# Will this change to a Trainium2 kernel pass its check?

The kernel runs 3 model parts in a row (f5, fnetb, gmlpl) on the 8 cores of one Trainium2 chip. It is written with Tile and Bass and kept as a source tree under src/, which a build step joins into one file. The check builds it, runs it in the instruction-level simulator with the race detector on, and compares the outputs with a reference. The source before the change passes.

## The change

~~~diff
--- a/src/common/split.py
+++ b/src/common/split.py
@@ -47,12 +47,12 @@
             last.append(self.free[i])
         return last
     def partial(self, s, parts, zT, w, width, tokens):
-        half = width // 2
-        s.need("pe", *tokens)
+        half, tokens = width // 2, [None] * (3 - len(tokens)) + tokens
         for q in range(2):
             for n in range(2):
                 ps, i = self.bank(s)
                 for c in range(3):
+                    s.need("pe", tokens[c])
                     mm = packed.full(self.nc, ps[:, 0:half], zT[:, c, 128 * q:128 * q + 128], w(c, half * n, half), c == 0, c == 2)
                 engine = ("dve", "act")[n]
                 s.need(engine, s.mark("pe", mm))
--- a/src/f5/layer.py
+++ b/src/f5/layer.py
@@ -88,7 +88,7 @@
     def spread(group, which, name, bank):
         gates[group.name].append(modulation.spread(env, rest, group, which, name, bank))
     warm(env, 7, 6)
-    late = block.run(env, C.LATE, got["late"], w["own_late"], gates["late"], columns, w, (0, 1, 2, 3, 3, 7), 2, 6,
+    late = block.run(env, C.LATE, got["late"], w["own_late"], gates["late"], columns, w, (0, 1, 2, 3, 3, 7), 2, 4,
                      lambda: spread(C.LATE, 5, "gate_f", 5))
     early = block.run(env, C.EARLY, got["early"], w["own_early"], gates["early"], columns, w, (4, 5, 6, 6, 6, 0), 4, 3)
     next(late)
--- a/src/fnetb/mixing.py
+++ b/src/fnetb/mixing.py
@@ -3,17 +3,28 @@
 from src.common.warm import warm
 from src.fnetb import config as C
 HALVES = ((0, 1, 2, 6, 7, 8), (3, 4, 5, 9, 10, 11))
-def products(env, sub, every, tiles, own):
-    nc, w, ident = env.nc, env.w, env.consts.ident
-    uT, ps = env.sb(f"uT{sub}", [128, 6, 128]), [env.ps(f"u_ps{sub}{i}", i, (128, 3, 128)) for i in range(2)]
-    out, ready = env.ps(f"y_ps{sub}", 2), []
-    with Section(env, f"mixing{sub}", [uT, *ps, out, w["ct"], w["cd"], w["sd"], own, *tiles, "ident"]) as s:
+def begin(env, sub, every, tile):
+    ps, ct = [env.ps(f"u_ps{sub}{i}", i, (128, 3, 128)) for i in range(2)], env.w["ct"]
+    with Section(env, f"mixing{sub}_1", [*ps, ct, tile]) as s:
         for half in range(2):
             for j in range(3):
                 f = 128 * (3 * half + j)
-                for slot in range(4):
+                for slot in (2, 3):
+                    mm = env.nc.tensor.matmul(ps[half][:, j, :], every(slot)[:, f:f + 128], ct[:, slot].rearrange("p h i -> p (h i)"), start=slot == 2, stop=False)
+        s.mark("pe", mm)
+    return ps
+def products(env, sub, every, tiles, own, begun=None):
+    nc, w, ident = env.nc, env.w, env.consts.ident
+    uT, ps = env.sb(f"uT{sub}", [128, 6, 128]), begun or [env.ps(f"u_ps{sub}{i}", i, (128, 3, 128)) for i in range(2)]
+    out, ready = env.ps(f"y_ps{sub}", 2), []
+    with Section(env, f"mixing{sub}", [uT, *ps, out, w["ct"], w["cd"], w["sd"], own, *(tiles[1:] if begun else tiles), "ident"]) as s:
+        for half in range(2):
+            for j in range(3):
+                f = 128 * (3 * half + j)
+                slots = (0, 1) if begun else (2, 3, 0, 1)
+                for slot in slots:
                     angles = w["ct"][:, slot].rearrange("p h i -> p (h i)")
-                    mm = nc.tensor.matmul(ps[half][:, j, :], every(slot)[:, f:f + 128], angles, start=slot == 0, stop=slot == 3)
+                    mm = nc.tensor.matmul(ps[half][:, j, :], every(slot)[:, f:f + 128], angles, start=slot == 2, stop=slot == 1)
             engine, copy = (("act", nc.scalar.copy), ("dve", nc.vector.tensor_copy))[half]
             s.need(engine, s.mark("pe", mm))
             ready.append(s.mark(engine, copy(uT[:, 3 * half:3 * half + 3, :], ps[half][:])))
@@ -25,8 +36,8 @@
                                        extra=residual if half else None, opens=not half, closes=bool(half))
         s.mark("pe", mm)
     return out
-def run(env, sub, every, tiles, own):
-    ps, w = products(env, sub, every, tiles, own), env.w
+def run(env, sub, every, tiles, own, begun=None):
+    ps, w = products(env, sub, every, tiles, own, begun), env.w
     norm = norms.Norm(env, f"ln_a{sub}", 2, C.EPS, 3, 6, 2)
     norm.measure(ps[:, 0:C.W])
     norm.root()
--- a/src/gmlpl/layer.py
+++ b/src/gmlpl/layer.py
@@ -23,8 +23,8 @@
         b.inner(s, gateT, lambda k, col, width: wgate[:, k, col:col + width], 6, folded.columns, [])
     yield
     env.enter("gm_mix")
-    zT = spatial.run(env, side, got, gateT, *w["pos"], w["g_s"], w["b_s"])
-    got = leave.send(env, ex, zT, w["gm_out"][0])
+    norm, mixed = spatial.run(env, side, got, *w["pos"], w["g_s"], w["b_s"])
+    got = leave.send(env, ex, norm, mixed, w["pos"][0], gateT, w["gm_out"][0])
     yield
     leave.finish(env, ex, got, w["gm_out"][1], y1)
 
--- a/src/gmlpl/leave.py
+++ b/src/gmlpl/leave.py
@@ -1,12 +1,13 @@
 from src.common import split
 from src.common.section import Section
-from src.gmlpl import config as C
+from src.gmlpl import config as C, spatial
 from src.gmlpl.enter import residual
-def send(env, ex, zT, wout):
+def send(env, ex, norm, mixed, wposT, gateT, wout):
     b, parts = split.Split(env, "gm2", 0, (0, 1, 2, 6)), split.parts_of(env, "gm2", C.D)
+    zT = env.sb("zT", [128, 3, C.T])
     b.open_banks()
-    with Section(env, "leave", [zT, wout]) as s:
-        b.partial(s, parts, zT, wout, C.D, [])
+    with Section(env, "leave", [zT, norm, *mixed, wposT, gateT, wout]) as s:
+        b.partial(s, parts, zT, wout, C.D, spatial.gated(env, s, zT, norm, mixed, wposT, gateT))
     return ex.scatter_parts("gm_got", parts)
 def finish(env, ex, got, bout, y1):
     banks = [env.ps(f"y2_ps{i}", 3 + i) for i in range(2)]
--- a/src/gmlpl/spatial.py
+++ b/src/gmlpl/spatial.py
@@ -31,7 +31,7 @@
         b.free[i] = s.mark("dve", nc.vector.tensor_copy(row[:], ps[0:12, 0:128]))
         s.ready(b.free[i], row)
     return side, row
-def run(env, side, got, gateT, wposT, bpos, g_s, b_s):
+def run(env, side, got, wposT, bpos, g_s, b_s):
     nc, k = env.nc, env.consts
     mixed = [env.ps(f"mixed_ps{c}", 3 + c) for c in range(3)]
     for c, ps in enumerate(mixed):
@@ -54,10 +54,13 @@
         nc.vector.scalar_tensor_tensor(tmp[:, q, :], side[:, q, :], mv[:, q, 0:1], g_s[:], ALU.subtract, ALU.mult)
     for q in range(2):
         nc.vector.tensor_scalar(norm[:, q, :], tmp[:, q, :], root[:, q:q + 1], None, ALU.mult)
-    zT = env.sb("zT", [128, 3, C.T])
+    return norm, mixed
+def gated(env, s, zT, norm, mixed, wposT, gateT):
+    tokens = []
     for c, ps in enumerate(mixed):
         for q in range(2):
-            nc.tensor.matmul(ps[:, 0:C.T], norm[:, q, 128 * c:128 * c + 128], wposT[:, q, :], start=False, stop=q == 1)
-        nc.vector.tensor_tensor(zT[:, c, :], ps[:, 0:C.T], gateT[:, c, :], ALU.mult)
-    return zT
+            mm = env.nc.tensor.matmul(ps[:, 0:C.T], norm[:, q, 128 * c:128 * c + 128], wposT[:, q, :], start=False, stop=q == 1)
+        s.need("dve", s.mark("pe", mm))
+        tokens.append(s.mark("dve", env.nc.vector.tensor_tensor(zT[:, c, :], ps[:, 0:C.T], gateT[:, c, :], ALU.mult)))
+    return tokens
 
--- a/src/schedule.py
+++ b/src/schedule.py
@@ -32,11 +32,12 @@
                 early = run_to_end(early)
                 env.w["folded"] = gmlpl_tables.Folded(env, 1)
                 env.w["folded"].fold("side", env.w["gm_side"][0])
-                warm(env, 7)
+                begun = mixing.begin(env, 1, x[0], x[1][0])
+                warm(env, 6)
             with round_of(env, {**f5_config.REST_BUFFERS, **fnetb_config.LAST_BUFFERS, **gmlpl_config.BUFFERS}) as ex:
                 fnetb.resume(env, x[1], "fn1_mix")
                 f5.store_late(env, every)
-                tail(env, ex, mixing.run(env, 1, *x), late, early)
+                tail(env, ex, mixing.run(env, 1, *x, begun), late, early)
 def tail(env, ex, x1, late, early):
     env.enter("fn1_ffn")
     hot, cold = fnetb.last(env, ex, 1, x1, (0, 1, 2, 3, 4)), fnetb.last(env, ex, 0, x1, (5, 6, 0, 1, 5))
~~~

## Review

Nothing has been printed yet except the change. The change splits waits in Split.partial, moves the gate product into the section "leave", and starts fnetb's mixing early. What does src/common/split.py hold, and who orders its banks?

~~~text
$ cat -n src/common/split.py | sed -n '1,80p'
1	from src.common import packed
2	from src.common.env import ACT, BF
3	from src.common.section import Section
4	from src.common.warm import fill
5	T = 256
6	class Split:
7	    def __init__(self, env, tag, n_blocks, banks):
8	        self.env, self.nc, self.tag, self.n_blocks, self.banks = env, env.nc, tag, n_blocks, banks
9	        self.xT = env.sb(f"{tag}_xT", [128, n_blocks, 2, 128]) if n_blocks else None
10	    def open_banks(self, n=4):
11	        self.ps = [self.env.ps(f"{self.tag}_ps{i}", bank) for i, bank in enumerate(self.banks[:n])]
12	        self.free, self.used = [None] * n, 0
13	    def bank(self, s):
14	        i = self.used % len(self.ps)
15	        self.used += 1
16	        s.touch(self.ps[i])
17	        s.need("pe", self.free[i])
18	        return self.ps[i], i
19	    def turn(self, s, every):
20	        tokens, at = [], 0
21	        for part, engine in enumerate(("dve", "act", "dve")):
22	            n = -(-(self.n_blocks - at) // (3 - part))
23	            ps, i = self.bank(s)
24	            view = ps[:].bitcast(BF)[:, 0:n * 256].rearrange("p (k q t) -> p k q t", k=n, q=2)
25	            for k in range(n):
26	                for q in range(2):
27	                    lo = 128 * (at + k)
28	                    mm = self.nc.tensor.transpose(view[:, k, q, :], every[:, q, lo:lo + 128], self.env.consts.ident[:])
29	            s.need(engine, s.mark("pe", mm))
30	            copy = self.nc.scalar.copy if engine == "act" else self.nc.vector.tensor_copy
31	            self.free[i] = s.mark(engine, copy(self.xT[:, at:at + n], view))
32	            tokens.append(self.free[i])
33	            at += n
34	        return tokens
35	    def inner(self, s, out, w, n_k, bias, tokens, which=range(3), busy=0):
36	        last = []
37	        for c in which:
38	            ps, i = self.bank(s)
39	            if c == which[0]:
40	                fill(self.env, busy, ps)
41	            for k in range(n_k):
42	                if k % 2 == 0:
43	                    s.need("pe", tokens[min(3 * k // n_k, 2)] if tokens else None)
44	                mm = self.nc.tensor.matmul(ps[:, 0:T], w(k, 128 * c, 128), self.xT[:, k].rearrange("p q t -> p (q t)"), start=k == 0, stop=k == n_k - 1)
45	            s.need("act", s.mark("pe", mm))
46	            self.free[i] = s.mark("act", self.nc.scalar.activation(out[:, c, :], ps[:, 0:T], ACT.Gelu_apprx_tanh, bias=bias[:, c:c + 1]))
47	            last.append(self.free[i])
48	        return last
49	    def partial(self, s, parts, zT, w, width, tokens):
50	        half = width // 2
51	        s.need("pe", *tokens)
52	        for q in range(2):
53	            for n in range(2):
54	                ps, i = self.bank(s)
55	                for c in range(3):
56	                    mm = packed.full(self.nc, ps[:, 0:half], zT[:, c, 128 * q:128 * q + 128], w(c, half * n, half), c == 0, c == 2)
57	                engine = ("dve", "act")[n]
58	                s.need(engine, s.mark("pe", mm))
59	                copy = self.nc.scalar.copy if n else self.nc.vector.tensor_copy
60	                self.free[i] = s.mark(engine, copy(parts[q][:, half * n:half * n + half], ps[:, 0:half]))
61	                s.ready(self.free[i], parts[q])
62	def block_in_steps(env, tag, every, wup, bup, wdown, width, banks):
63	    b = Split(env, tag, 6, banks)
64	    hidT, parts = env.sb(f"{tag}_hidT", [128, 3, T]), parts_of(env, tag, width)
65	    b.open_banks()
66	    with Section(env, f"{tag}_0", [b.xT, hidT, every, wup, bup, "ident", "zeros"]) as s:
67	        b.inner(s, hidT, wup, 6, bup, b.turn(s, every), range(2), busy=3)
68	    yield
69	    b.open_banks()
70	    with Section(env, f"{tag}_1", [b.xT, hidT, wup, bup, wdown]) as s:
71	        b.partial(s, parts, hidT, wdown, width, b.inner(s, hidT, wup, 6, bup, [], range(2, 3)))
72	    return parts
73	def parts_of(env, tag, width):
74	    return [env.sb(f"{tag}_part{q}", [128, width]) for q in range(2)]
75	def block(env, tag, every, wup, bup, wdown, width, banks):
76	    b = Split(env, tag, 6, banks)
77	    hidT, parts = env.sb(f"{tag}_hidT", [128, 3, T]), parts_of(env, tag, width)
78	    b.open_banks()
79	    with Section(env, tag, [b.xT, hidT, every, wup, bup, wdown, "ident", "zeros"]) as s:
80	        tokens = b.turn(s, every)
~~~

The change's new code relies on Section objects with need, mark and ready. How does src/common/section.py order a section's instructions against Tile and against each other?

~~~text
$ cat -n src/common/section.py | sed -n '1,80p'
1	from src.common.stream import Blocks, Row
2	SETS = 3
3	class Section:
4	    def __init__(self, env, name, tiles):
5	        self.env, self.nc, self.name, self.tiles = env, env.nc, name, []
6	        for tile in tiles:
7	            self.touch(tile)
8	        if not hasattr(env, "section_sems"):
9	            env.section_sems = [{e: env.tc.alloc_semaphore(f"sec{i}_{e}") for e in ("pe", "act", "dve")} for i in range(SETS)]
10	            env.sections = 0
11	        self.sems = env.section_sems[env.sections % SETS]
12	        env.sections += 1
13	        self.engines = {"pe": env.nc.tensor, "act": env.nc.scalar, "dve": env.nc.vector}
14	        self.marked = dict.fromkeys(self.sems, 0)
15	        self.seen = {e: dict.fromkeys(self.sems, 0) for e in self.sems}
16	        self.done = {}
17	    def __enter__(self):
18	        self.guard = self.env.tc.tile_critical(name=self.name, done=self.done)
19	        self.guard.__enter__()
20	        return self
21	    def __exit__(self, *error):
22	        for engine, n in self.marked.items():
23	            if n and not error[0]:
24	                self.done.setdefault((self.sems[engine], n), []).extend(t[:] for t in self.tiles)
25	        return self.guard.__exit__(*error)
26	    def touch(self, used):
27	        if isinstance(used, str):
28	            used = [getattr(self.env.consts, used)]
29	        elif isinstance(used, Row):
30	            used = [used.tile, self.env.consts.ones]
31	        elif isinstance(used, Blocks):
32	            used = used.tiles
33	        else:
34	            used = [used]
35	        self.tiles += [tile for tile in used if all(tile is not t for t in self.tiles)]
36	    def mark(self, engine, instruction):
37	        instruction.then_inc(self.sems[engine], 1)
38	        self.marked[engine] += 1
39	        return engine, self.marked[engine]
40	    def need(self, engine, *tokens):
41	        latest = {}
42	        for token in tokens:
43	            if token is not None:
44	                latest[token[0]] = max(latest.get(token[0], 0), token[1])
45	        for source, value in latest.items():
46	            if self.seen[engine][source] < value:
47	                self.engines[engine].wait_ge(self.sems[source], value)
48	                self.seen[engine][source] = value
49	    def last(self, engine):
50	        return engine, self.marked[engine]
51	    def ready(self, token, *tiles):
52	        tiles = [t for tile in tiles for t in (tile.tiles if isinstance(tile, Blocks) else [tile])]
53	        self.done.setdefault((self.sems[token[0]], token[1]), []).extend(t[:] for t in tiles)
~~~

The change calls mixing.begin before a new round opens in src/schedule.py. What is the order of rounds, tiles and phases in src/schedule.py?

~~~text
$ cat -n src/schedule.py | sed -n '1,80p'
1	from src.common import consts
2	from src.common.arena import Arena
3	from src.common.env import Env
4	from src.common.exchange import round_of
5	from src.common.order import run as run_to_end
6	from src.common.stream import Stream
7	from src.common.warm import warm
8	from src.f5 import config as f5_config, layer as f5
9	from src.fnetb import config as fnetb_config, layer as fnetb, mixing, tables as fnetb_tables
10	from src.gmlpl import config as gmlpl_config, layer as gmlpl, tables as gmlpl_tables
11	STAGES = ["start", "x0", "x1", "f5_mod", "f5_front", "f5_qkv", "f5_att", "f5_sent", "f5_out", "f5_norm", "f5_ffn",
12	          "fn0_mix", "fn0_ffn", "fn0_rest", "f5_early", "fn1_mix", "fn1_ffn", "fn1_early", "gm_in", "gm_mix", "gm_out", "end"]
13	LIMIT = 212800
14	def run(tc, ins, outs):
15	    plan = consts.PLAN + f5_config.PLAN + fnetb_config.PLAN + gmlpl_config.PLAN
16	    with tc.sbuf_pool(name="sbuf", bufs=1) as sbuf, tc.psum_pool(name="psum", bufs=1) as psum:
17	        env = Env(tc, ins, outs, Arena(sbuf, psum, plan, STAGES, LIMIT))
18	        env.stream = Stream(env)
19	        biases, norms = {**f5.BIASES, **fnetb.BIASES, **gmlpl.BIASES}, {**fnetb.NORM_ROWS, **gmlpl.NORM_ROWS}
20	        rows = [("f5_mod", name, lambda env, n=name: env.stream.row(n, env.ins[biases[n]])) for name in biases]
21	        rows += [("f5_qkv", f"row_{name}", lambda env, n=name: env.stream.row(n, env.ins[norms[n]])) for name in norms]
22	        late = [("f5_front", "late consts", lambda env: env.consts.late(env))]
23	        env.loads = f5.HEAD + f5.loads(rows, fnetb.EARLY_LOADS + gmlpl.EARLY_LOADS) + late + fnetb.LOADS + gmlpl.LOADS
24	        with tc.manual_schedule():
25	            with round_of(env, {**f5_config.BUFFERS, **fnetb_config.FIRST_BUFFERS}) as ex:
26	                env.consts = consts.Consts(env, lambda: env.enter("start"))
27	                env.enter("x0")
28	                every, late, early = f5.run(env, ex)
29	                fillers = (lambda: (next(early), fnetb_tables.affine(env, 0, "b", (2, 3)),
30	                                    fnetb_tables.affine(env, 1, "a", (2, 3)), warm(env, 12)), lambda: env.enter("f5_early"))
31	                x = fnetb.first(env, ex, lambda s: every[:, s, :], [every], late, fillers)
32	                early = run_to_end(early)
33	                env.w["folded"] = gmlpl_tables.Folded(env, 1)
34	                env.w["folded"].fold("side", env.w["gm_side"][0])
35	                warm(env, 7)
36	            with round_of(env, {**f5_config.REST_BUFFERS, **fnetb_config.LAST_BUFFERS, **gmlpl_config.BUFFERS}) as ex:
37	                fnetb.resume(env, x[1], "fn1_mix")
38	                f5.store_late(env, every)
39	                tail(env, ex, mixing.run(env, 1, *x), late, early)
40	def tail(env, ex, x1, late, early):
41	    env.enter("fn1_ffn")
42	    hot, cold = fnetb.last(env, ex, 1, x1, (0, 1, 2, 3, 4)), fnetb.last(env, ex, 0, x1, (5, 6, 0, 1, 5))
43	    next(hot)
44	    next(cold)
45	    warm(env, 8)
46	    fnetb_tables.affine(env, 1, "b", (3, 4))
47	    gmlpl_tables.norms(env, (5, 6))
48	    env.w["folded"].fold("gate", env.w["gm_gate"][0])
49	    env.w["folded"].side_bias(*env.w["gm_side"], 3)
50	    warm(env, 4)
51	    env.w["folded"].gate_bias(*env.w["gm_gate"], 4)
52	    warm(env, 5)
53	    next(hot)
54	    next(cold)
55	    y1 = next(hot)
56	    gm = gmlpl.run(env, ex, y1)
57	    next(gm)
58	    next(cold)
59	    warm(env, 13, 4)
60	    f5.send_rest(ex, late, early)
61	    next(gm)
62	    next(hot, None)
63	    next(gm)
64	    f5.store_rest(env, ex)
65	    next(gm)
66	    next(cold)
67	    next(cold, None)
68	    warm(env, 5)
69	    for g in (1, 0):
70	        fnetb.store_set(env, ex, g)
71	    next(gm, None)
~~~

src/schedule.py builds Arena with a plan, a stage list and LIMIT 212800. How does src/common/arena.py place SBUF and PSUM tiles?

~~~text
$ cat -n src/common/arena.py | sed -n '1,80p'
1	import random
2	from concourse import mybir
3	ALIGN = 32
4	BANK = 2048
5	SEEDS = 60
6	def haste(placed, at, size, a, b):
7	    cost = 0
8	    for lo, hi, x, y in placed:
9	        if lo < at + size and at < hi:
10	            gap = a - y if y < a else x - b
11	            cost += {1: 8, 2: 3, 3: 1}.get(gap, 0)
12	    return cost
13	def fit(plan, stages, order, limit):
14	    placed, out, total = [], {}, 0
15	    for i in order:
16	        name, size, first, last = plan[i]
17	        a, b = stages.index(first), stages.index(last)
18	        size, at = -(-size // ALIGN) * ALIGN, 0
19	        for lo, hi, x, y in sorted(placed):
20	            if x <= b and a <= y and lo < at + size and at < hi:
21	                at = hi
22	        if at + size > limit:
23	            return None
24	        total += haste(placed, at, size, a, b)
25	        placed.append((at, at + size, a, b))
26	        out[name] = at
27	    return total, out
28	def solve(plan, stages, limit):
29	    assert len({e[0] for e in plan}) == len(plan), "two entries share a name"
30	    assert all(stages.index(a) <= stages.index(b) for _, _, a, b in plan), "an entry ends before it starts"
31	    fits = []
32	    for seed in range(SEEDS):
33	        rnd = random.Random(seed)
34	        weight = [e[1] * (1 + (0.5 * rnd.random() if seed else 0)) for e in plan]
35	        fits.append(fit(plan, stages, sorted(range(len(plan)), key=lambda i: -weight[i]), limit))
36	    fits = [f for f in fits if f]
37	    assert fits, f"no fit within {limit}; bytes per stage: {peaks(plan, stages)}"
38	    return min(fits, key=lambda f: f[0])[1]
39	def peaks(plan, stages):
40	    return {s: sum(size for _, size, a, b in plan if stages.index(a) <= i <= stages.index(b)) for i, s in enumerate(stages)}
41	class Arena:
42	    def __init__(self, sbuf, psum, plan, stages, limit):
43	        self.sbuf, self.psum = sbuf, psum
44	        self.offsets = solve(plan, stages, limit)
45	        self.sizes = {name: size for name, size, _, _ in plan}
46	    def tile(self, name, shape, dtype):
47	        words = 1
48	        for n in shape[1:]:
49	            words *= n
50	        size = words * mybir.dt.size(dtype)
51	        assert size <= self.sizes[name], f"{name}: {size} bytes, {self.sizes[name]} planned"
52	        return self.sbuf.tile(shape, dtype, name=name, offset=self.offsets[name])
53	    def bank(self, name, first, shape=(128, 512), dtype=mybir.dt.float32):
54	        return self.psum.tile(list(shape), dtype, name=name, offset=first * BANK)
~~~

mixing.begin leaves three accumulations open in each of two banks, closed later by products. What do the documents say about the start flag's effect on the rest of a PSUM bank?

~~~text
$ grep -rnE 'start ?= ?True|start=|accumulat.*(bank|start)|(bank|zero).*accumulat' docs
(library or docs, not printed)
~~~

The grep pointed to docs/trainium-docs/memories/02-psum.md lines 14 and 156 to 173: a start clears the written-bits of the whole bank on the quadrants that its matmul writes, and two groups open at once in one bank and quadrant cannot both use a start. Exactly what happens in the simulator at a start while a group is open?

~~~text
$ cat -n docs/trainium-docs/memories/02-psum.md | sed -n '154,176p'
(library or docs, not printed)
~~~

The PSUM page pointed to a group check in the simulator, which a flag can turn off. src/fnetb/mixing.py issues its products with nc.tensor.matmul and with no argument for the group check. Where in src is skip_group_check set, or the matmul function wrapped?

~~~text
$ grep -rnE 'skip_group|group_check|start=|def matmul|tensor\.matmul ?=' src
src/gmlpl/tables.py:37:                self.nc.tensor.matmul(ps[:, i, k:k + 1], row(128 * k, 128), row.ones(1), start=True, stop=True)
src/gmlpl/tables.py:50:        self.nc.tensor.matmul(ps[:], row.ones(1), row(0, C.MINE), start=True, stop=False)
src/gmlpl/tables.py:52:            self.nc.tensor.matmul(ps[:], self.bias[:, k:k + 1], w(k, 0, C.MINE), start=False, stop=k == 7)
src/gmlpl/tables.py:59:            self.nc.tensor.matmul(ps[:, c:c + 1], row(128 * c, 128), row.ones(1), start=True, stop=False)
src/gmlpl/tables.py:61:                self.nc.tensor.matmul(ps[:, c:c + 1], w(k, 128 * c, 128), self.bias[:, k:k + 1], start=False, stop=k == 7)
src/gmlpl/enter.py:14:            env.nc.tensor.matmul(ps[32 * g:32 * g + 32, lo:lo + size], left, right, start=True, stop=True)
src/gmlpl/spatial.py:38:        nc.tensor.matmul(ps[:, 0:C.T].rearrange("p (q t) -> p q t", q=2), k.ones[0:1, 0:128], bpos, start=True, stop=False)
src/gmlpl/spatial.py:40:            nc.tensor.matmul(ps[:, 0:C.T], b_s[:, 128 * c:128 * c + 128], wposT[:, q, :], start=False, stop=False)
src/gmlpl/spatial.py:60:            nc.tensor.matmul(ps[:, 0:C.T], norm[:, q, 128 * c:128 * c + 128], wposT[:, q, :], start=False, stop=q == 1)
src/common/warm.py:7:        env.nc.tensor.matmul(ps[:, 0:512], env.consts.zeros[:, 0:128], env.consts.zeros[:], start=True, stop=True)
src/common/split.py:44:                mm = self.nc.tensor.matmul(ps[:, 0:T], w(k, 128 * c, 128), self.xT[:, k].rearrange("p q t -> p (q t)"), start=k == 0, stop=k == n_k - 1)
src/common/stream.py:81:        env.nc.tensor.matmul(ps[n * g:n * g + n, 0:width], row.ones(n), row(width * g, width), start=True, stop=True)
src/common/stream.py:87:        env.nc.tensor.matmul(ps[:, c:c + 1], row(128 * c, 128), row.ones(1), start=True, stop=True)
src/common/packed.py:17:                mm = nc.tensor.matmul(out[g * n:(g + 1) * n, lo:lo + size], left, right, start=opens and k == 0, stop=closes and k == len(terms[g]) - 1)
src/common/packed.py:22:        nc.tensor.matmul(ps[g * n:g * n + n, 0:width], bias.ones(n), bias(g * stride + at, width), start=True, stop=False)
src/common/packed.py:25:        mm = nc.tensor.matmul(out[lo:lo + 64], left[:, lo:lo + 64], right, start=start, stop=stop)
src/common/norms.py:15:        self.landed = nc.tensor.matmul(self.ps[:], k.same_row[self.G], apart[:].rearrange("p g s -> p (g s)"), start=True, stop=True)
src/fnetb/mixing.py:16:                    mm = nc.tensor.matmul(ps[half][:, j, :], every(slot)[:, f:f + 128], angles, start=slot == 0, stop=slot == 3)
src/f5/rope.py:33:            nc.tensor.matmul(ps[:, 0:384], rope[0:64, 128 + 128 * i:256 + 128 * i], csT[:, 384 * u:384 * u + 384], start=True, stop=True)
src/f5/attention.py:26:            mm = self.nc.tensor.matmul(ps[:, u, 0:384], self.q[h][:, cols(g, j)], self.k[h][:, 384 * u:384 * u + 384], start=True, stop=True)
src/f5/attention.py:35:            mm = self.nc.tensor.matmul(self.m_ps[:, j, :], self.neg[:, 2 * unit + j:2 * unit + j + 1], self.env.consts.ident[:], start=True, stop=True)
src/f5/attention.py:48:                mm = self.nc.tensor.matmul(self.e_ps[b][:, j, :], self.k[h][:, r], self.q[h][:, tokens], start=True, stop=True)
src/f5/attention.py:57:                mm = self.nc.tensor.matmul(ps[:, j, h, :], self.p[h][:, i, cols(g, j)], self.v[:, i, h, :], start=i == 0, stop=i == 5)
src/f5/qkv.py:21:    nc.tensor.matmul(ps[:], b[0:1, at:at + 128], env.consts.ones[0:1, 0:1], start=True, stop=False)
src/f5/qkv.py:23:        nc.tensor.matmul(ps[:], env.w[f"w{name}"][:, k, :], m0[:, k:k + 1], start=False, stop=k == 7)
src/f5/qkv.py:43:            mm = self.env.nc.tensor.matmul(ps[:, 0:384], self.w[:, k, :], self.xT[u][:, k, :], start=k == 0, stop=k == 7)
src/f5/qkv.py:69:                nc.tensor.matmul(ps[:, at - lo:at - lo + size], w[:, k, :], self.xT[u][:, k, first:first + size], start=k == 0, stop=k == 7)
src/f5/qkv.py:78:        nc.tensor.matmul(out[:, 0:n], self.env.consts.ident[:], parts[0][:, 0:n], start=True, stop=False)
src/f5/qkv.py:79:        nc.tensor.matmul(out[:, 0:n], self.rope[:, 0:128], parts[1][:, 0:n], start=False, stop=True)
src/f5/modulation.py:40:            self.nc.tensor.matmul(out, left(self.which[j // 2]), cut(right(j // 2), j % 2, self.turned), start=start, stop=not start)
src/f5/modulation.py:107:            mm = env.nc.tensor.matmul(ps[g * n:g * n + n, 0:w], env.consts.sum4_b[0:32, j:j + 1].to_broadcast([32, n]), part[:, at:at + w], start=i == 0, stop=i == 1)
~~~

02-psum.md says the simulator raises on a start while another group of that bank and quadrant is open; no src line turns the check off. Whether the build is refused earlier stays open. src/common/section.py passes the name and the done table to tile_critical. Which pages of docs describe tile_critical with done?

~~~text
$ grep -rnE tile_critical docs
(library or docs, not printed)
~~~

Section.done lists tiles under semaphore counts, the final ones and those given to ready, and the change moves the gate product into the section "leave". How does the complete spatial.run look before the change?

~~~text
$ cat -n src/gmlpl/spatial.py | sed -n '1,66p'
1	from src.common import norms, packed
2	from src.common.section import Section
3	from src.common.warm import fill, warm
4	from src.common.env import ACT, ALU, F32
5	from src.gmlpl import config as C
6	def side_columns(env, b, every, wside, bside):
7	    nc, k = env.nc, env.consts
8	    side, st = env.sb("side", [128, 2, C.MINE]), env.fp("side_st", [128, 2, 6])
9	    row = env.fp("side_row", [12, 128])
10	    b.open_banks()
11	    with Section(env, "side", [b.xT, every, side, st, wside, bside, "ident", "ones", "eye", "zeros"]) as s:
12	        tokens, taken = b.turn(s, every), []
13	        banks = [b.bank(s) for q in range(2)]
14	        for ps, i in banks:
15	            for part in range(2):
16	                packed.full(nc, ps[:, 0:C.MINE], k.ones[0:1, 0:128], bside[:, part, :], part == 0, False)
17	        for q, (ps, i) in enumerate(banks):
18	            for j in range(6):
19	                if j % 2 == 0:
20	                    s.need("pe", tokens[j // 2])
21	                mm = packed.full(nc, ps[:, 0:C.MINE], b.xT[:, j, q, :], wside[:, j, :], False, j == 5)
22	            s.need("act", s.mark("pe", mm))
23	            b.free[i] = s.mark("act", nc.scalar.activation(side[:, q, :], ps[:, 0:C.MINE], ACT.Gelu_apprx_tanh))
24	            s.need("dve", b.free[i])
25	            taken.append(s.mark("dve", nc.vector.bn_stats(st[:, q, :], side[:, q, :])))
26	        ps, i = b.bank(s)
27	        fill(env, 4, ps)
28	        s.need("pe", *taken)
29	        mm = nc.tensor.transpose(ps[0:12, 0:128], st[:].rearrange("p q s -> p (q s)"), k.ident_f[:])
30	        s.need("dve", s.mark("pe", mm))
31	        b.free[i] = s.mark("dve", nc.vector.tensor_copy(row[:], ps[0:12, 0:128]))
32	        s.ready(b.free[i], row)
33	    return side, row
34	def run(env, side, got, gateT, wposT, bpos, g_s, b_s):
35	    nc, k = env.nc, env.consts
36	    mixed = [env.ps(f"mixed_ps{c}", 3 + c) for c in range(3)]
37	    for c, ps in enumerate(mixed):
38	        nc.tensor.matmul(ps[:, 0:C.T].rearrange("p (q t) -> p q t", q=2), k.ones[0:1, 0:128], bpos, start=True, stop=False)
39	        for q in range(2):
40	            nc.tensor.matmul(ps[:, 0:C.T], b_s[:, 128 * c:128 * c + 128], wposT[:, q, :], start=False, stop=False)
41	    ps = env.ps("side_back", 6, (128, 8, 2, 6))
42	    nc.tensor.transpose(ps[:].rearrange("p r q s -> p (r q s)"), got[:], k.ident_f[0:96, 0:96])
43	    warm(env, 11)
44	    every = env.sb("side_ev", [128, 2, 8, 6], F32)
45	    nc.vector.tensor_copy(every[:].rearrange("p q r s -> p r q s"), ps[:])
46	    mv = env.sb("side_mv", [128, 2, 2], F32)
47	    for q in range(2):
48	        nc.vector.bn_aggr(mv[:, q, :], every[:, q, :, :].rearrange("p r s -> p (r s)"))
49	    root = env.sb("side_rs", [128, 2], F32)
50	    norms.rstd(env, root[:], mv[:, :, 1], C.EPS)
51	    norm = env.sb("side_n", [128, 2, C.MINE])
52	    tmp = env.sb("side_tmp", [128, 2, C.MINE])
53	    for q in range(2):
54	        nc.vector.scalar_tensor_tensor(tmp[:, q, :], side[:, q, :], mv[:, q, 0:1], g_s[:], ALU.subtract, ALU.mult)
55	    for q in range(2):
56	        nc.vector.tensor_scalar(norm[:, q, :], tmp[:, q, :], root[:, q:q + 1], None, ALU.mult)
57	    zT = env.sb("zT", [128, 3, C.T])
58	    for c, ps in enumerate(mixed):
59	        for q in range(2):
60	            nc.tensor.matmul(ps[:, 0:C.T], norm[:, q, 128 * c:128 * c + 128], wposT[:, q, :], start=False, stop=q == 1)
61	        nc.vector.tensor_tensor(zT[:, c, :], ps[:, 0:C.T], gateT[:, c, :], ALU.mult)
62	    return zT
~~~

The docs grep pointed to docs/trainium-docs/programming-models/02-tile.md for sections and done; the placement of the parts is still open. What do the docs say of a pool tile placed by offset over a tile that is used later?

~~~text
$ grep -rnE 'offset=|overlap.*tile|deadlock.*(tile|slot)|tile.*deadlock' docs/trainium-docs/programming-models/02-tile.md
(library or docs, not printed)
~~~

Partial's callers at src/common/split.py line 71 and src/gmlpl/leave.py line 9 pass one and no tokens. What are the plan entries of gmlpl, with the sizes that the Arena places?

~~~text
$ cat -n src/gmlpl/config.py | sed -n '1,30p'
1	from src.common import norms
2	from src.common.cores import EIGHT
3	from src.common.env import BF, F32
4	from src.common.stream import Blocks
5	T, D, WIDE, MINE, INPUT = 256, 1024, 3072, 384, 768
6	EPS = 1e-5
7	SHARDS = {"gmlpl_g_s0": (EIGHT,), "gmlpl_b_s0": (EIGHT,), "gmlpl_w_out0": (EIGHT, None)}
8	WSIDE = Blocks("wside", 8, MINE, 8, "fn0_mix", "fn1_ffn")
9	WGATE = Blocks("wgate", 8, MINE, 8, "fn0_rest", "fn1_ffn")
10	WOUT = Blocks("wout", 3, D, 3, "fn1_mix", "gm_out")
11	WEIGHTS = [WSIDE, WGATE, WOUT]
12	BUFFERS = {"h_all": ([128, 2, INPUT], BF), "side_got": ([96, 128], F32), **{f"gm_gotq{q}": ([128, D], BF) for q in range(2)}, **{f"y2_all{h}": ([128, 2, D // 2], BF) for h in range(2)}}
13	PLAN = [
14	    ("wpos", 1024, "f5_mod", "gm_mix"), ("wposT", 1024, "f5_ffn", "gm_mix"), ("bpos", 512, "f5_mod", "gm_mix"),
15	    ("gm_gain", 32, "fn0_ffn", "gm_in"), ("gm_bias", 32, "fn0_ffn", "gm_in"), ("side_b", 1536, "fn1_ffn", "gm_in"),
16	    ("gate_b", 32, "fn1_ffn", "gm_mix"), ("wside_m", 4608, "f5_early", "gm_in"), ("wgate_m", 4608, "fn1_ffn", "gm_in"), ("g_s", 768, "fn1_ffn", "gm_mix"),
17	    ("b_s", 768, "fn1_ffn", "gm_mix"), ("h_rows", 1536, "fn1_ffn", "gm_in"),
18	    ("h_all", 3072, "fn1_mix", "gm_in"), ("gm_xT", 3072, "gm_in", "gm_in"), ("side", 1536, "gm_in", "gm_mix"),
19	    ("side_st", 64, "gm_in", "gm_mix"), ("side_row", 512, "gm_in", "gm_mix"), ("side_got", 512, "fn1_mix", "gm_mix"),
20	    ("side_ev", 384, "gm_in", "gm_mix"), ("side_mv", 32, "gm_in", "gm_mix"), ("side_rs", 32, "gm_in", "gm_mix"), ("side_tmp", 1536, "gm_mix", "gm_mix"),
21	    ("side_n", 1536, "gm_mix", "gm_mix"), ("gateT", 1536, "gm_in", "gm_mix"), ("zT", 1536, "gm_mix", "gm_out"),
22	    *((f"gm2_part{_q}", 2048, "gm_out", "gm_out") for _q in range(2)), *((f"gm_gotq{_q}", 2048, "fn1_mix", "gm_out") for _q in range(2)), ("y2", 2048, "gm_out", "gm_out"),
23	    ("y2_all0", 2048, "fn1_mix", "end"), ("y2_all1", 2048, "fn1_mix", "end"),
24	] + norms.plan("ln_in", 4, "fn1_ffn", "gm_in")
25	for _w in WEIGHTS:
26	    PLAN += _w.plan()
~~~

The gmlpl plan has gm2_part0 and gm2_part1 of 2048 bytes at gm_out alone and side_n of 1536 bytes at gm_mix alone. The grep pointed to 02-tile.md lines 48 to 65: where tiles placed by offset overlap, Tile holds back the first write to one of them until the last user of each tile written before on those bytes is through. What does the page say when one instruction uses both tiles?

~~~text
$ cat -n docs/trainium-docs/programming-models/02-tile.md | sed -n '46,114p'
(library or docs, not printed)
~~~

02-tile.md line 62 says the compile stops with a deadlock when one and the same instruction has its source tile and its destination tile on shared bytes; whether a section counts so stays open. gm2_part0 and gm2_part1 likely overlie side_n, which leave now reads and releases only at its end. Does the build stop on that cycle before the simulator reaches the mixing accumulations?

## Verdict

1. The change moves the last reads of side_n, wposT and gateT from ordinary code in spatial.run into the section leave, which also writes gm2_part0 and gm2_part1.
2. Before, side_n and gateT had their last use ahead of leave. src/gmlpl/config.py lines 21 and 22 let them end at gm_mix and start the parts at gm_out, so Arena.fit may share their bytes.
3. Now Section.__exit__ lists side_n under the final counts of leave, which include the copies into the parts. If a part lies on bytes of side_n, Tile holds back the first write to that part until the last user of side_n is through: likely a cycle, if the bytes meet. First fit puts side_n and the parts into the lowest holes, so an overlap is likely; the offsets were not printed and this stays open, and so does Tile's treatment of two such tiles in one section.
4. The awaits inside partial are sound: gated returns three DVE tokens, and split.py line 71 is padded to its third chunk.
5. begin issues start at slot 2 for three j in one bank, without a stop. 02-psum.md lines 156 and 169 say that a second start clears the bits of a group open in the same bank and quadrant, and that the simulator raises there unless skip_group_check is set. Nothing in src sets it, so the kernel likely fails there even if it builds.
6. The build comes first, so the slot cycle weighs most: deadlock.

Forecast: deadlock.

## The check

~~~text
tile_stack_f5_fnetb_gmlpl.py: 34 modules, 1727 lines
E   concourse.bass_interp.DeadlockException: Deadlock detected!
E   Tile gm2_part0_2838 (needed by I-3564, InstRemoteWaitInc from src/common/section.py:19) is waiting for a slot of tag 'offset=8192 bytes=2048 bufs=1 align_bytes=32' of pool 'sbuf' (bufs=1); live tiles on the bytes of that tag's free slots: side_n_2832.
E   If tiles on the same bytes must be live at the same time, give one of them other bytes, for example with offset= or a larger ring window.
Core 0 deadlocked waiting for tile slot gm2_part0_2838 (space=SB, bytes=262144, tag=Some("offset=8192 bytes=2048 bufs=1 align_bytes=32_sbuf_95")) in I-3564
(cores stuck: [0]; every core's waits and its program are in check.log)
1 failed
~~~

## Finding the cause

The message answers the question: the build stops, as gm2_part0 waits for a slot at offset 8192 that side_n still holds. This run is to find whether planning the parts from gm_mix on removes the cycle, and what the check then says of the open PSUM question in mixing.begin.

The message names gm2_part0, which waits for bytes at offset 8192 while side_n is still live there, in an entry wait from src/common/section.py line 19. src/gmlpl/config.py line 21 ends side_n at gm_mix and line 22 starts the parts at gm_out, so Arena.fit may put them on shared bytes. Before the change spatial.run finished with side_n in ordinary code ahead of the section leave. Now leave.py passes norm, which is side_n, into the section leave, where gated reads it and partial writes the parts. The tile side_n is released at the end of that section, and the section cannot start before gm2_part0 has its slot, so each waits for the other. Parts planned from gm_mix on cannot share bytes with side_n, gateT or wposT.

~~~diff
--- a/src/gmlpl/config.py
+++ b/src/gmlpl/config.py
@@ -19,7 +19,7 @@
     ("side_st", 64, "gm_in", "gm_mix"), ("side_row", 512, "gm_in", "gm_mix"), ("side_got", 512, "fn1_mix", "gm_mix"),
     ("side_ev", 384, "gm_in", "gm_mix"), ("side_mv", 32, "gm_in", "gm_mix"), ("side_rs", 32, "gm_in", "gm_mix"), ("side_tmp", 1536, "gm_mix", "gm_mix"),
     ("side_n", 1536, "gm_mix", "gm_mix"), ("gateT", 1536, "gm_in", "gm_mix"), ("zT", 1536, "gm_mix", "gm_out"),
-    *((f"gm2_part{_q}", 2048, "gm_out", "gm_out") for _q in range(2)), *((f"gm_gotq{_q}", 2048, "fn1_mix", "gm_out") for _q in range(2)), ("y2", 2048, "gm_out", "gm_out"),
+    *((f"gm2_part{_q}", 2048, "gm_mix", "gm_out") for _q in range(2)), *((f"gm_gotq{_q}", 2048, "fn1_mix", "gm_out") for _q in range(2)), ("y2", 2048, "gm_out", "gm_out"),
     ("y2_all0", 2048, "fn1_mix", "end"), ("y2_all1", 2048, "fn1_mix", "end"),
 ] + norms.plan("ln_in", 4, "fn1_ffn", "gm_in")
 for _w in WEIGHTS:
~~~

The kernel likely builds, because the parts no longer share bytes with a tile that the section leave reads. The run then likely stops in mixing.begin, where a second start reaches a bank whose first accumulation is still open, or else gives wrong values there.

~~~text
tile_stack_f5_fnetb_gmlpl.py: 34 modules, 1727 lines
E   concourse.bass_interp.WorkerFailure: Worker process crashed during simulation: 2 (exit code 1), 4 (exit code 1), 5 (exit code 1), 6 (exit code 1), 7 (exit code 1), 8 (exit code 1)
E   Worker 2 raised RuntimeError: I-2134: start=True matmul into u_ps10_2128 clears the has_written bits of its PSUM bank on partitions 0-127 while an accumulation group is still open there (no stop=True yet): that group's next start=False matmul would overwrite its partial sums instead of accumulating
E   caused by RuntimeError: in instruction I-2134: OpDebugInfo(OpDebugInfoData { op_name: None, tensorizer_id: None, filename: Some("tile_stack_f5_fnetb_gmlpl.py"), lineno: Some(1433), bass_funcname: Some("fnetb_mixing__begin"), kernel_name: Some("test_tile_stack_f5_fnetb_gmlpl:timed_kernel"), 
E   (The other workers' errors are in this exception's `raised`, and on stderr.)
1 failed
~~~

The build now passes, and the run raises at a second start into u_ps10 with a group open, in mixing.begin. Does src/common/packed.py already hold a case where one start opens a bank and later column ranges join the same group?

~~~text
$ cat -n src/common/packed.py | sed -n '1,50p'
1	def rows_by_weight(nc, ps, groups, width, stride, lhs, rhs, n_k, bias=None, extra=None, at=0, ks=None, opens=True, closes=True):
2	    n = 128 // groups
3	    terms = []
4	    for g in range(groups):
5	        col = g * stride + at
6	        mine = [(lhs(k), rhs(k, col, width), 0, width) for k in ks or range(n_k)]
7	        if bias is not None:
8	            mine.insert(0, (bias.ones(n), bias(col, width), 0, width))
9	        if extra is not None:
10	            mine = mine[:-1] + extra(g) + mine[-1:]
11	        terms.append(mine)
12	    for k in range(max(map(len, terms))):
13	        for g in range(groups):
14	            if k < len(terms[g]):
15	                left, right, lo, size = terms[g][k]
16	                out = ps(g) if callable(ps) else ps
17	                mm = nc.tensor.matmul(out[g * n:(g + 1) * n, lo:lo + size], left, right, start=opens and k == 0, stop=closes and k == len(terms[g]) - 1)
18	    return mm
19	def bias_first(nc, ps, groups, width, stride, bias, at=0):
20	    n = 128 // groups
21	    for g in range(groups):
22	        nc.tensor.matmul(ps[g * n:g * n + n, 0:width], bias.ones(n), bias(g * stride + at, width), start=True, stop=False)
23	def full(nc, out, left, right, start, stop):
24	    for lo in (0, 64):
25	        mm = nc.tensor.matmul(out[lo:lo + 64], left[:, lo:lo + 64], right, start=start, stop=stop)
26	    return mm
27	def two(first, second, n_k):
28	    return lambda k, col, width: (first if k < n_k else second)(k % n_k, col, width)
29	def row_picks(ident, src, rows, lo, width):
30	    return [(ident[0:src.shape[0], rows.start:rows.stop], src[:, lo:lo + width], 0, width)]
31	def picks(ident, src, n, w, rows, lo, width):
32	    out, at = [], lo
33	    while at < lo + width:
34	        piece, c = divmod(at, w)
35	        size = min(w - c, lo + width - at)
36	        out.append((ident[:, piece * n + rows.start:piece * n + rows.stop], src[:, c:c + size], at - lo, size))
37	        at += size
38	    return out
~~~

02-psum.md lines 166 to 170 give the simulator's conditions. The change is now in src. What are the exact lines of begin and products that a patch must edit?

~~~text
$ cat -n src/fnetb/mixing.py | sed -n '1,42p'
1	from src.common import norms, packed
2	from src.common.section import Section
3	from src.common.warm import warm
4	from src.fnetb import config as C
5	HALVES = ((0, 1, 2, 6, 7, 8), (3, 4, 5, 9, 10, 11))
6	def begin(env, sub, every, tile):
7	    ps, ct = [env.ps(f"u_ps{sub}{i}", i, (128, 3, 128)) for i in range(2)], env.w["ct"]
8	    with Section(env, f"mixing{sub}_1", [*ps, ct, tile]) as s:
9	        for half in range(2):
10	            for j in range(3):
11	                f = 128 * (3 * half + j)
12	                for slot in (2, 3):
13	                    mm = env.nc.tensor.matmul(ps[half][:, j, :], every(slot)[:, f:f + 128], ct[:, slot].rearrange("p h i -> p (h i)"), start=slot == 2, stop=False)
14	        s.mark("pe", mm)
15	    return ps
16	def products(env, sub, every, tiles, own, begun=None):
17	    nc, w, ident = env.nc, env.w, env.consts.ident
18	    uT, ps = env.sb(f"uT{sub}", [128, 6, 128]), begun or [env.ps(f"u_ps{sub}{i}", i, (128, 3, 128)) for i in range(2)]
19	    out, ready = env.ps(f"y_ps{sub}", 2), []
20	    with Section(env, f"mixing{sub}", [uT, *ps, out, w["ct"], w["cd"], w["sd"], own, *(tiles[1:] if begun else tiles), "ident"]) as s:
21	        for half in range(2):
22	            for j in range(3):
23	                f = 128 * (3 * half + j)
24	                slots = (0, 1) if begun else (2, 3, 0, 1)
25	                for slot in slots:
26	                    angles = w["ct"][:, slot].rearrange("p h i -> p (h i)")
27	                    mm = nc.tensor.matmul(ps[half][:, j, :], every(slot)[:, f:f + 128], angles, start=slot == 2, stop=slot == 1)
28	            engine, copy = (("act", nc.scalar.copy), ("dve", nc.vector.tensor_copy))[half]
29	            s.need(engine, s.mark("pe", mm))
30	            ready.append(s.mark(engine, copy(uT[:, 3 * half:3 * half + 3, :], ps[half][:])))
31	        lhs = lambda k: uT[:, k % 6, 64 * (k // 6):64 * (k // 6) + 64]
32	        residual = lambda g: packed.row_picks(ident, own, range(64), C.W * g, C.W)
33	        for half, ks in enumerate(HALVES):
34	            s.need("pe", ready[half])
35	            mm = packed.rows_by_weight(nc, out, C.G, C.W, C.W, lhs, packed.two(w["cd"], w["sd"], 6), 12, ks=ks,
36	                                       extra=residual if half else None, opens=not half, closes=bool(half))
37	        s.mark("pe", mm)
38	    return out
39	def run(env, sub, every, tiles, own, begun=None):
40	    ps, w = products(env, sub, every, tiles, own, begun), env.w
41	    norm = norms.Norm(env, f"ln_a{sub}", 2, C.EPS, 3, 6, 2)
42	    norm.measure(ps[:, 0:C.W])
~~~

The grep of docs pointed to docs/trainium-docs/memories/02-psum.md lines 105 to 145 for the written-bits. Does a matmul without start onto columns whose bits are clear simply overwrite?

~~~text
$ cat -n docs/trainium-docs/memories/02-psum.md | sed -n '105,145p'
(library or docs, not printed)
~~~

Six workers are listed as crashed, with the error of worker 2 printed; a group that spans three column ranges is the candidate. Does check.log print other raised errors beside the one for u_ps10?

~~~text
$ grep -rnE 'RuntimeError|Race|conflict|uninit|raised' check.log
17:RuntimeError: in instruction I-2134: OpDebugInfo(OpDebugInfoData { op_name: None, tensorizer_id: None, filename: Some("tile_stack_f5_fnetb_gmlpl.py"), lineno: Some(1433), bass_funcname: Some("fnetb_mixing__begin"), kernel_name: Some("test_tile_stack_f5_fnetb_gmlpl:timed_kernel"), a
33:RuntimeError: I-2134: start=True matmul into u_ps10_2128 clears the has_written bits of its PSUM bank on partitions 0-127 while an accumulation group is still open there (no stop=True yet): that group's next start=False matmul would overwrite its partial sums instead of accumulating
35:RuntimeError: in instruction I-2134: OpDebugInfo(OpDebugInfoData { op_name: None, tensorizer_id: None, filename: Some("tile_stack_f5_fnetb_gmlpl.py"), lineno: Some(1433), bass_funcname: Some("fnetb_mixing__begin"), kernel_name: Some("test_tile_stack_f5_fnetb_gmlpl:timed_kernel"), a
51:RuntimeError: I-2134: start=True matmul into u_ps10_2128 clears the has_written bits of its PSUM bank on partitions 0-127 while an accumulation group is still open there (no stop=True yet): that group's next start=False matmul would overwrite its partial sums instead of accumulating
53:RuntimeError: in instruction I-2134: OpDebugInfo(OpDebugInfoData { op_name: None, tensorizer_id: None, filename: Some("tile_stack_f5_fnetb_gmlpl.py"), lineno: Some(1433), bass_funcname: Some("fnetb_mixing__begin"), kernel_name: Some("test_tile_stack_f5_fnetb_gmlpl:timed_kernel"), a
69:RuntimeError: I-2134: start=True matmul into u_ps10_2128 clears the has_written bits of its PSUM bank on partitions 0-127 while an accumulation group is still open there (no stop=True yet): that group's next start=False matmul would overwrite its partial sums instead of accumulating
71:RuntimeError: in instruction I-2134: OpDebugInfo(OpDebugInfoData { op_name: None, tensorizer_id: None, filename: Some("tile_stack_f5_fnetb_gmlpl.py"), lineno: Some(1433), bass_funcname: Some("fnetb_mixing__begin"), kernel_name: Some("test_tile_stack_f5_fnetb_gmlpl:timed_kernel"), a
87:RuntimeError: I-2134: start=True matmul into u_ps10_2128 clears the has_written bits of its PSUM bank on partitions 0-127 while an accumulation group is still open there (no stop=True yet): that group's next start=False matmul would overwrite its partial sums instead of accumulating
89:RuntimeError: in instruction I-2134: OpDebugInfo(OpDebugInfoData { op_name: None, tensorizer_id: None, filename: Some("tile_stack_f5_fnetb_gmlpl.py"), lineno: Some(1433), bass_funcname: Some("fnetb_mixing__begin"), kernel_name: Some("test_tile_stack_f5_fnetb_gmlpl:timed_kernel"), a
[cut]
~~~

The printed lines of check.log repeat the same start error and show no other; in packed.py, picks yields column ranges that rows_by_weight can add to a group opened over the full width, and 02-psum.md lines 112 and 129 show that clear bits make a matmul without start overwrite. Does one start and one stop per bank let the early products pass?

The message names a start into u_ps10 while a group is still open on partitions 0-127. In src/fnetb/mixing.py lines 10 to 13, begin starts at slot 2 for each of three j and never stops, and ps[half] with its three ranges of 128 columns lies in one bank. The start of j equal to 1 therefore clears the bits of j equal to 0 before products adds slots 0 and 1. Before the change each j ran from start to stop in one go, so no group was open at the next start. In this patch one group spans each bank: it opens at begin's first matmul into that bank, later ranges find clear bits and overwrite, and products closes it at the last j, since a stop at an earlier j would leave later ranges without a group.

~~~diff
--- a/src/fnetb/mixing.py
+++ b/src/fnetb/mixing.py
@@ -10,7 +10,7 @@
             for j in range(3):
                 f = 128 * (3 * half + j)
                 for slot in (2, 3):
-                    mm = env.nc.tensor.matmul(ps[half][:, j, :], every(slot)[:, f:f + 128], ct[:, slot].rearrange("p h i -> p (h i)"), start=slot == 2, stop=False)
+                    mm = env.nc.tensor.matmul(ps[half][:, j, :], every(slot)[:, f:f + 128], ct[:, slot].rearrange("p h i -> p (h i)"), start=slot == 2 and j == 0, stop=False)
         s.mark("pe", mm)
     return ps
 def products(env, sub, every, tiles, own, begun=None):
@@ -24,7 +24,7 @@
                 slots = (0, 1) if begun else (2, 3, 0, 1)
                 for slot in slots:
                     angles = w["ct"][:, slot].rearrange("p h i -> p (h i)")
-                    mm = nc.tensor.matmul(ps[half][:, j, :], every(slot)[:, f:f + 128], angles, start=slot == 2, stop=slot == 1)
+                    mm = nc.tensor.matmul(ps[half][:, j, :], every(slot)[:, f:f + 128], angles, start=slot == 2, stop=slot == 1 and (j == 2 or not begun))
             engine, copy = (("act", nc.scalar.copy), ("dve", nc.vector.tensor_copy))[half]
             s.need(engine, s.mark("pe", mm))
             ready.append(s.mark(engine, copy(uT[:, 3 * half:3 * half + 3, :], ps[half][:])))
~~~

The run likely gets past mixing.begin and products without an error about open groups, and the check likely passes, since each range of columns is overwritten once and then gathers its three further slots before the copy to uT.

~~~text
tile_stack_f5_fnetb_gmlpl.py: 34 modules, 1727 lines
Relative error of output 0 in the simulator: 2.405e-03
Relative error of output 1 in the simulator: 4.561e-03
Relative error of output 2 in the simulator: 6.136e-03
1 passed
~~~

The fix was run again with one part left out at a time (lines of the changed kernel):
- src/fnetb/mixing.py:13: needed; without it: E   concourse.bass_interp.WorkerFailure: Worker process crashed during simulation: 1 (exit code 1), 2 (exit code 1), 3 (exit code 1), 4 (exit code 1), 5 (exit code 1), 6 (exit code 1), 7 (exit code 1)
- src/fnetb/mixing.py:27: needed; without it: E   concourse.bass_interp.WorkerFailure: Worker process crashed during simulation: 1 (exit code 1), 2 (exit code 1), 3 (exit code 1), 4 (exit code 1), 5 (exit code 1), 6 (exit code 1), 7 (exit code 1)
- src/gmlpl/config.py:22: needed; without it: E   concourse.bass_interp.DeadlockException: Deadlock detected!

## Why

The change moved the last reads of side_n from ordinary code in src/gmlpl/spatial.py into the section leave, where partial also writes gm2_part0; Section.__exit__ lists side_n under leave's final counts. The first message shows an instruction from src/common/section.py line 19 needing gm2_part0 while side_n is live on its bytes. Planning the parts from gm_mix got past the build; leaving that edit out brought a deadlock back. Whether gateT or wposT would also have collided was not isolated.

A second fault lay behind it: begin in src/fnetb/mixing.py issued a start into u_ps10 while a group was open. One group per bank, closed by products, passed.

In these runs, side_n and gm2_part0 planned onto shared bytes failed with both used inside leave, while side_n's last read ahead of leave, or separate bytes, held.

Read before the verdict: src/common/split.py:1-80, src/common/section.py:1-80, src/schedule.py:1-80, src/common/arena.py:1-80, docs/trainium-docs/memories/02-psum.md:154-176, src/gmlpl/spatial.py:1-66, src/gmlpl/config.py:1-30, docs/trainium-docs/programming-models/02-tile.md:46-114.
